# Will this change to a Trainium2 kernel pass its check?

The kernel runs 4 model parts in a row (deberta, fastc, griffin, zamba) on the 8 cores of one Trainium2 chip. It is written with Tile and Bass and kept as a source tree under src/, which a build step joins into one file. The check builds it, runs it in the instruction-level simulator with the race detector on, and compares the outputs with a reference. The source before the change passes.

## The change

~~~diff
--- a/src/common/stream.py
+++ b/src/common/stream.py
@@ -10,7 +10,7 @@
         nc, sem, slot, count = self.k.nc, self.sem[i % SLOTS], self.slots[i % SLOTS], before
         for kind, at, pitch, src in parts:
             if kind == "b":
-                pieces = [(slot[16 * r : 16 * r + 16, at : at + src.shape[2]], src[r]) for r in range(8)]
+                pieces = [(slot[:, at : at + src.shape[2]], src)]
             else:
                 src = src.rearrange("c p n -> p c n") if kind == "a" else src.rearrange("(c p) n -> p c n", p=128)
                 start = at // pitch * pitch
--- a/src/deberta/attention.py
+++ b/src/deberta/attention.py
@@ -10,7 +10,11 @@
             counts.append(heads.scale(k, counts[-1], 0, H, 0, k["mix"], T))
         if h == 10:
             counts.append(heads.turn_back(k, counts[-1], H, 0, k["mix"], k["mixT"], k["rev"], bias, T))
-    heads.attend(k, 0, H, k["keys"], k["values"], k["qT"], pair("p"), pair("pt"), pair("s"), lambda h: k[f"pos{h // 3}"][0:T, h % 3, :], T, between)
+    def pos(h):
+        if h in (3, 6, 9):
+            k.nc.vector.wait_ge(k.got[4 + h // 3], 48)
+        return k[f"pos{h // 3}"][0:T, h % 3, :]
+    heads.attend(k, 0, H, k["keys"], k["values"], k["qT"], pair("p"), pair("pt"), pair("s"), pos, T, between)
     for i, (lo, w) in enumerate(HALVES):
         begin_rows(k, k.bank(i)[0:T, 0:w], k["x16"][0:T, lo : lo + w], k["row_bo"][:, lo : lo + w], k["ident"])
     n = heads.scale(k, counts[-1], 0, H, 1, k["mix"], T)
--- a/src/deberta/config.py
+++ b/src/deberta/config.py
@@ -8,6 +8,6 @@
 FF = 3072
 EPS = 1e-5
 FIRST = 0
-WK, WV, WQ, WO, UP, DOWN = 0, 1, 2, 3, 4, 8
+WK, WQ, WV, WO, UP, DOWN = 0, 1, 2, 3, 4, 8
 HALVES = ((0, 512), (512, 256))
 
--- a/src/deberta/load.py
+++ b/src/deberta/load.py
@@ -15,12 +15,10 @@
     for name, src in ROWS:
         nc.scalar.dma_start(out=k[name][:], in_=k.ins["deberta_" + src].rearrange("(o f) -> o f", o=1)).then_inc(k.got[3], 16)
     done[(k.got[3], 16 * len(ROWS))] = [k[name][:] for name, _ in ROWS]
-def load_bias(k, done):
+def load_bias(k, j):
     nc, flat = k.nc, k.ins["deberta_pos_bias"]
-    for j in range(4):
-        for row, n, first in windows(k.pid_sp):
-            at = flat[3 * j : 3 * j + 3, bass.ds(768 - n - first, 768)]
-            src = bass.AP(tensor=at.tensor, offset=at.offset, ap=[[1, n], [1535, 3], [1, 768]])
-            nc.sync.dma_start(out=k[f"pos{j}"][T - row - n : T - row, :, :], in_=src).then_inc(k.got[4 + j], 16)
-        done[(k.got[4 + j], 48)] = [k[f"pos{j}"][:]]
+    for row, n, first in windows(k.pid_sp):
+        at = flat[3 * j : 3 * j + 3, bass.ds(768 - n - first, 768)]
+        src = bass.AP(tensor=at.tensor, offset=at.offset, ap=[[1, n], [1535, 3], [1, 768]])
+        nc.sync.dma_start(out=k[f"pos{j}"][T - row - n : T - row, :, :], in_=src).then_inc(k.got[4 + j], 16)
 
--- a/src/deberta/plan.py
+++ b/src/deberta/plan.py
@@ -30,7 +30,7 @@
 MAIN = "x16 qT s0 s1 p0 p1 pt0 pt1 mix mixT norm x1T wide_gm wide_bm row_gm row_bm row_bo row_bdown hidT keys values pos0 pos1 pos2 pos3 y0"
 def loads(ins):
     w = lambda n: ins["deberta_w_" + n]
-    out = [[("", 0, D, w(n)[:, :])] for n in ("k", "v", "q", "o")]
+    out = [[("", 0, D, w(n)[:, :])] for n in ("k", "q", "v", "o")]
     out += [[("", 0, D, w("up")[:, D * j : D * j + D])] for j in range(4)]
     out += [[("", 0, D, w("down")[D * j : D * j + D, :])] for j in range(4)]
     return out
--- a/src/deberta/qkv.py
+++ b/src/deberta/qkv.py
@@ -29,7 +29,7 @@
         mm.then_inc(k.pe, 1)
         out.append(ps)
     return out
-def keys_values(k, n, ws, done):
+def keys(k, n, ws, done):
     p, a, v, g = n
     nc = k.nc
     nc.tensor.wait_ge(k.dve, v - 1)
@@ -40,18 +40,21 @@
         bias = k["cols0"][:, m].unsqueeze(2).to_broadcast([128, 3, OWN])
         nc.vector.wait_ge(k.pe, p + half + 1)
         nc.vector.tensor_tensor(out=k["keys_own"][:, m, :], in0=ps, in1=bias, op=ALU.add).then_inc(k.dve, 1)
+    done[(k.dve, v + 2)] = [k["keys_own"][:]]
+    return p + 2, a, v + 2, g
+def values(k, n, ws, done):
+    p, a, v, g = n
+    nc, w = k.nc, ws.view(FIRST + WV, C, D)
     nc.tensor.wait_ge(ws.sem[WV], 16)
-    w = ws.view(FIRST + WV, C, D)
     for i, (lo, width) in enumerate(((0, 512), (512, 256))):
         ps = k.bank(2 + i)[0:OWN, 0:width]
         for c in range(C):
             mm = nc.tensor.matmul(ps, lhsT=k["xT"][:, c, EDGE : EDGE + OWN], rhs=w[:, c, lo : lo + width], start=c == 0, stop=c == C - 1)
         mm.then_inc(k.pe, 1)
-        nc.scalar.wait_ge(k.pe, p + 3 + i)
+        nc.scalar.wait_ge(k.pe, p + 1 + i)
         nc.scalar.copy(out=k["values_own"][0:OWN, lo : lo + width], in_=ps).then_inc(k.act, 1)
-    done[(k.dve, v + 2)] = [k["keys_own"][:]]
     done[(k.act, a + 2)] = [k["values_own"][:]]
-    return p + 4, a + 2, v + 2, g
+    return p + 2, a + 2, v, g
 def queries(k, n, ws):
     p, a, v, g = n
     nc, b8 = k.nc, k["stat"][:, 56:62]
--- a/src/schedule.py
+++ b/src/schedule.py
@@ -52,21 +52,26 @@
 def deberta(k, ws):
     nc, loads = k.nc, d_plan.loads(k.ins)
     with section(k, "d_keys") as done:
-        for i in range(3):
-            ws.load(i, loads[i], done)
+        ws.load(0, loads[0], done)
+        ws.load(1, loads[1], done)
         k.pid_act, k.pid_sp = nc.scalar.partition_id(), nc.sync.partition_id()
         d_load.load_rows(k, done)
-        d_load.load_bias(k, done)
+        d_load.load_bias(k, 0)
+        done[(k.got[4], 48)] = [k["pos0"][:]]
+        ws.load(2, loads[2], done)
         n = build_consts(k)
         n = d_qkv.turn_x(k, n)
-        n = d_qkv.keys_values(k, n, ws, done)
+        n = d_qkv.keys(k, n, ws, done)
         n = d_qkv.queries(k, n, ws)
+        n = d_qkv.values(k, n, ws, done)
         f_load.load_small(k, done)
         close(k, done, n, "ident twice rev ones ones32 half cols0 stat x16 xT qT vrows vrows2 w0 w1 w2 banks0 banks1 banks2 banks3")
     gather(k, k["keys"][:], k["keys_own"][:].rearrange("p m t -> p (m t)"), "R p f -> S p R f")
     gather(k, k["values"][:], k["values_own"][0:96, :], "R (c i) f -> S (R i) c f", c=6)
     with section(k, "d_main") as done:
         nc.sync.wait_ge(k.scored, 1)
+        for j in range(1, 4):
+            d_load.load_bias(k, j)
         for i in range(3, 12):
             ws.load(i, loads[i], done)
         load_rows(k, k["vrows2"], g_load.rows(k) + z_load.rows(k), k.got[3])
@@ -132,8 +137,6 @@
         close(k, done, n, f_plan.MAIN + " g_diaga g_diagb cols2 ident twice ones half stat w0 w3 w4 banks0 banks1 banks2 banks3")
     gather(k, k["g_h"][:], k["g_hs"][:], "R p c t -> S p R c t")
     scatter(k, k["g_x1"][:], k["g_xs"][:], "R p S t -> S p R t")
-    gather(k, k["y1all"][:, :], k["y1"][4:100, :], "R p f -> S (R p) f")
-    k.nc.sync.dma_start(out=k.outs[1][:, :], in_=k["y1all"][:, :])
 def griffin(k, ws):
     with section(k, "g_in") as done:
         n = g_inproj.branches(k, (0, 0, 0, 0), ws, done)
@@ -142,7 +145,9 @@
         n = z_fold.fold_in(k, n, ws, (*z_fold.PG, *z_fold.U[0:2]))
         close(k, done, n, "g_h g_upa g_upb g_diaga g_diagb g_sidea g_sideb cols2 g_c half w6 w7 w8 banks0 banks1 banks2")
     gather(k, k["g_ub"][:], k["g_ucb"][0:32, :], "R (b i) t -> S (R i) b t", b=2)
-    gather(k, k["g_ua"][:], k["g_uca"][:], "R p t -> S p R t")
+    receive(k, send(k, k["g_ua"][:], k["g_uca"][:], "R p t -> S p R t"), hold=True)
+    gather(k, k["y1all"][:, :], k["y1"][4:100, :], "R p f -> S (R p) f")
+    k.nc.scalar.dma_start(out=k.outs[1][:, :], in_=k["y1all"][:, :])
     with section(k, "g_recur") as done:
         n = g_gates.gates(k, (0, 0, 0, 0), ws)
         n = g_gates.recur(k, n, done)
~~~

## Review

The diff moves bias loads, the value projection and the y1all gather, and merges the eight pieces of a kind b part into one transfer. This look opens src/schedule.py to see which sections, gathers and semaphores surround the moved lines, and how section, close, gather, send and receive come into that file.

~~~text
$ cat -n src/schedule.py | sed -n '1,80p'
1	from concourse import bass
2	from src.common import exchange
3	from src.common.arena import BF, Kit
4	from src.common.consts import build_consts, place_consts
5	from src.common.exchange import gather, receive, scatter, send
6	from src.common.section import close, section
7	from src.common.stream import Stream
8	from src.common.vectors import load_rows, turn_rows
9	from src.deberta import attention as d_attention
10	from src.deberta import ffn as d_ffn
11	from src.deberta import load as d_load
12	from src.deberta import plan as d_plan
13	from src.deberta import qkv as d_qkv
14	from src.fastc import attention as f_attention
15	from src.fastc import conv as f_conv
16	from src.fastc import ffn as f_ffn
17	from src.fastc import finish as f_finish
18	from src.fastc import load as f_load
19	from src.fastc import plan as f_plan
20	from src.fastc import qkv as f_qkv
21	from src.fastc.config import F1DOWN, F1UP, F2DOWN, F2UP
22	from src.griffin import gates as g_gates
23	from src.griffin import handover as g_handover
24	from src.griffin import inproj as g_inproj
25	from src.griffin import load as g_load
26	from src.griffin import mlp as g_mlp
27	from src.griffin import outproj as g_outproj
28	from src.griffin import plan as g_plan
29	from src.zamba import fold as z_fold
30	from src.zamba import inproj as z_inproj
31	from src.zamba import load as z_load
32	from src.zamba import outproj as z_outproj
33	from src.zamba import plan as z_plan
34	from src.zamba import ssd as z_ssd
35	LANDING = ("keys", "values", "f_keys", "f_values", "g_h", "g_x1", "g_ua", "g_ub", "g_sa", "g_sb", "g_x2", "g_ss8", "g_hid0", "g_hid1", "g_hid2", "z_x", "z_v0", "z_v1", "z_ss", "y3all")
36	def run(tc, ins, outs, stack):
37	    k = Kit(tc, ins, outs, stack)
38	    place_consts(k)
39	    ws = Stream(k)
40	    d_plan.place(k)
41	    f_plan.place(k)
42	    g_plan.place(k)
43	    z_plan.place(k)
44	    for i in range(3):
45	        k.t[f"y{i}all"] = k.nc.dram_tensor(f"y{i}all", list(outs[i].shape), BF)
46	    stack.enter_context(tc.manual_schedule())
47	    with exchange.open_exchange(k, [k[n] for n in (*LANDING, "y0all", "y1all", "y2all")]):
48	        y0 = deberta(k, ws)
49	        fastc(k, ws, y0)
50	        y2 = griffin(k, ws)
51	        zamba(k, ws, y2)
52	def deberta(k, ws):
53	    nc, loads = k.nc, d_plan.loads(k.ins)
54	    with section(k, "d_keys") as done:
55	        for i in range(3):
56	            ws.load(i, loads[i], done)
57	        k.pid_act, k.pid_sp = nc.scalar.partition_id(), nc.sync.partition_id()
58	        d_load.load_rows(k, done)
59	        d_load.load_bias(k, done)
60	        n = build_consts(k)
61	        n = d_qkv.turn_x(k, n)
62	        n = d_qkv.keys_values(k, n, ws, done)
63	        n = d_qkv.queries(k, n, ws)
64	        f_load.load_small(k, done)
65	        close(k, done, n, "ident twice rev ones ones32 half cols0 stat x16 xT qT vrows vrows2 w0 w1 w2 banks0 banks1 banks2 banks3")
66	    gather(k, k["keys"][:], k["keys_own"][:].rearrange("p m t -> p (m t)"), "R p f -> S p R f")
67	    gather(k, k["values"][:], k["values_own"][0:96, :], "R (c i) f -> S (R i) c f", c=6)
68	    with section(k, "d_main") as done:
69	        nc.sync.wait_ge(k.scored, 1)
70	        for i in range(3, 12):
71	            ws.load(i, loads[i], done)
72	        load_rows(k, k["vrows2"], g_load.rows(k) + z_load.rows(k), k.got[3])
73	        z_load.load_small(k, k.got[3])
74	        done[(k.got[3], 16 * 27)] = [k["vrows2"][:], k["z_wdt"][:], k["z_heads"][:]]
75	        n = d_attention.attend(k, (0, 0, 0, 0))
76	        n = d_ffn.project(k, n, ws)
77	        f_plan.load_behind_deberta(k, ws, done, n)
78	        n = d_ffn.normed(k, n)
79	        n = f_load.turn_small(k, n)
80	        n = d_ffn.ffn(k, n, ws)
~~~

The lines show d_keys, d_main and the two landing gathers, and where k.scored is waited on by sync. Lines 81 to 160, with fastc, the start of griffin and the place that now holds the y1all gather, are what this look opens: what else uses k.outs and the queue there?

~~~text
$ cat -n src/schedule.py | sed -n '81,160p'
81	        close(k, done, n, d_plan.MAIN + " " + f_plan.PREPARED + " ident rev ones half cols0 stat banks0 banks1 banks2 banks3")
82	    return send(k, k["y0all"][:, :], k["y0"][4:100, :], "R p f -> S (R p) f")
83	def fastc(k, ws, y0):
84	    with section(k, "f_first") as done:
85	        nc, loads = k.nc, g_plan.loads(k.ins)
86	        n = f_ffn.first_norm(k, (0, 0, 0, 0))
87	        n = f_ffn.half_step(k, n, 24, ws, "f1", F1UP, F1DOWN, k["y0"])
88	        n = f_load.diagonals(k, n)
89	        for i in range(2):
90	            nc.sync.wait_ge(k.upped, 32 + 8 * i)
91	            ws.load(24 + i, loads[i], done)
92	        nc.sync.wait_ge(k.pe, n[0])
93	        ws.load(26, loads[2], done)
94	        ws.load(27, loads[3], done)
95	        n = f_ffn.normed(k, n, 6, True, "a")
96	        n = f_qkv.qkv(k, n, ws, done)
97	        nc.sync.wait_ge(k.pe, n[0])
98	        ws.load(28, loads[4], done)
99	        n = turn_rows(k, n, k["vrows2"], k["cols2"], 7)
100	        n = g_load.constants(k, n)
101	        close(k, done, n, f_plan.FIRST_PART + " vrows2 cols2 g_c ident twice ones half stat w5 banks0 banks1 banks2 banks3")
102	    receive(k, y0, hold=True)
103	    k.nc.scalar.dma_start(out=k.outs[0][:, :], in_=k["y0all"][:, :])
104	    gather(k, k["f_keys"][:], k["f_keys_own"][:].rearrange("p m t -> p (m t)"), "R p f -> S p R f")
105	    gather(k, k["f_values"][:], k["f_values_own"][0:96, :], "R (c i) f -> S (R i) c f", c=6)
106	    with section(k, "f_main") as done:
107	        k.nc.gpsimd.memset(k["fu2"][:], 0.0).then_inc(k.pool, 1)
108	        n = f_attention.attend(k, (0, 0, 0, 1), ws)
109	        z_loads = z_plan.loads(k)
110	        nc.sync.wait_ge(k.pe, n[0])
111	        ws.load(29, loads[5], done)
112	        n = f_ffn.normed(k, n, 0, False, "c")
113	        n = f_conv.gated(k, n, ws)
114	        nc.sync.wait_ge(k.pe, n[0])
115	        ws.load(30, z_loads[0], done)
116	        n = f_conv.convolve(k, n, ws)
117	        nc.sync.wait_ge(k.pe, n[0])
118	        ws.load(31, z_loads[1], done)
119	        n = f_ffn.normed(k, n, 1, False, "f2")
120	        n = f_ffn.half_step(k, n, 40, ws, "f2", F2UP, F2DOWN, k["fx"])
121	        n = g_load.fold_in(k, n, ws)
122	        n = g_load.diagonals(k, n)
123	        n = g_load.fold_mlp(k, n, ws)
124	        for i in range(2):
125	            nc.sync.wait_ge(k.upped, 48 + 8 * i)
126	            ws.load(32 + i, z_loads[2 + i], done)
127	        nc.sync.wait_ge(k.pe, n[0])
128	        for i in range(2):
129	            ws.load(34 + i, z_loads[4 + i], done)
130	        n = f_finish.finish(k, n)
131	        n = g_handover.prepare(k, n, done)
132	        close(k, done, n, f_plan.MAIN + " g_diaga g_diagb cols2 ident twice ones half stat w0 w3 w4 banks0 banks1 banks2 banks3")
133	    gather(k, k["g_h"][:], k["g_hs"][:], "R p c t -> S p R c t")
134	    scatter(k, k["g_x1"][:], k["g_xs"][:], "R p S t -> S p R t")
135	    gather(k, k["y1all"][:, :], k["y1"][4:100, :], "R p f -> S (R p) f")
136	    k.nc.sync.dma_start(out=k.outs[1][:, :], in_=k["y1all"][:, :])
137	def griffin(k, ws):
138	    with section(k, "g_in") as done:
139	        n = g_inproj.branches(k, (0, 0, 0, 0), ws, done)
140	        k.nc.sync.wait_ge(k.pe, n[0])
141	        ws.load(36, z_plan.loads(k)[6], done)
142	        n = z_fold.fold_in(k, n, ws, (*z_fold.PG, *z_fold.U[0:2]))
143	        close(k, done, n, "g_h g_upa g_upb g_diaga g_diagb g_sidea g_sideb cols2 g_c half w6 w7 w8 banks0 banks1 banks2")
144	    gather(k, k["g_ub"][:], k["g_ucb"][0:32, :], "R (b i) t -> S (R i) b t", b=2)
145	    gather(k, k["g_ua"][:], k["g_uca"][:], "R p t -> S p R t")
146	    with section(k, "g_recur") as done:
147	        n = g_gates.gates(k, (0, 0, 0, 0), ws)
148	        n = g_gates.recur(k, n, done)
149	        n = z_load.constants(k, n)
150	        n = z_fold.fold_in(k, n, ws, (*z_fold.U[2:], *z_fold.Z[0:1]))
151	        names = " ".join(f"g_{x}{t}" for x in ("u", "uc", "keep", "ti", "root", "trail", "side") for t in "ab")
152	        close(k, done, n, names + " w1 g_c z_heads z_headf z_eps z_skip z_tri z_diag ident cols2 w7 w8 w9 w10 banks0 banks1")
153	    gather(k, k["g_sb"][:], k["g_gsb"][0:32, :], "R (b i) t -> S (R i) b t", b=2)
154	    gather(k, k["g_sa"][:], k["g_gsa"][:], "R p t -> S p R t")
155	    with section(k, "g_out") as done:
156	        n = g_outproj.project(k, (0, 0, 0, 0), ws, done)
157	        close(k, done, n, "g_sa g_sb g_x1 g_x2T g_sq g_c cols2 ones ones32 w2 banks3")
158	    gather(k, k["g_x2"][:], k["g_x2b"][:], "R p t -> S p R t")
159	    gather(k, k["g_ss8"][:], k["g_ssrow"][:], "R p t -> S (R p) t")
160	    for m in range(3):
~~~

Next is src/common/section.py, named on line 6 of schedule.py: what do section and close order, and how does the done dictionary become a wait?

~~~text
$ cat -n src/common/section.py | sed -n '1,70p'
1	from contextlib import contextmanager
2	@contextmanager
3	def section(k, name):
4	    done = {}
5	    with k.tc.tile_critical(name=name, done=done):
6	        yield done
7	def close(k, done, n, names):
8	    tensors = [k[name] for name in names.split()]
9	    for sem, count in zip((k.pe, k.act, k.dve, k.pool), n):
10	        if count:
11	            done.setdefault((sem, count), []).extend(t[:] for t in tensors)
~~~

A first hazard is the count on k.got[5] to k.got[7], whose increments move into d_main, while those of k.got[4] stay in d_keys. Which lines increment or wait on k.got, and which wait on or clear k.scored?

~~~text
$ grep -rnE 'got\[|scored|sem_clear|clear\(' src
src/deberta/load.py:11:        nc.scalar.dma_start(out=k["x16"][row : row + n, :], in_=x[bass.ds(first, n), :]).then_inc(k.got[0], 16)
src/deberta/load.py:14:        nc.scalar.dma_start(out=k["vrows"][at : at + src.shape[0], :], in_=src).then_inc(k.got[1], 16)
src/deberta/load.py:16:        nc.scalar.dma_start(out=k[name][:], in_=k.ins["deberta_" + src].rearrange("(o f) -> o f", o=1)).then_inc(k.got[3], 16)
src/deberta/load.py:17:    done[(k.got[3], 16 * len(ROWS))] = [k[name][:] for name, _ in ROWS]
src/deberta/load.py:24:            nc.sync.dma_start(out=k[f"pos{j}"][T - row - n : T - row, :, :], in_=src).then_inc(k.got[4 + j], 16)
src/deberta/load.py:25:        done[(k.got[4 + j], 48)] = [k[f"pos{j}"][:]]
src/deberta/qkv.py:10:    nc.tensor.wait_ge(k.got[0], 48)
src/deberta/qkv.py:16:    nc.tensor.wait_ge(k.got[1], 96)
src/schedule.py:69:        nc.sync.wait_ge(k.scored, 1)
src/schedule.py:72:        load_rows(k, k["vrows2"], g_load.rows(k) + z_load.rows(k), k.got[3])
src/schedule.py:73:        z_load.load_small(k, k.got[3])
src/schedule.py:74:        done[(k.got[3], 16 * 27)] = [k["vrows2"][:], k["z_wdt"][:], k["z_heads"][:]]
src/common/arena.py:22:        for name in ("scored", "topped", "exped", "turned", "copied0", "copied1", "mixed", "upped", "acted"):
src/common/heads.py:17:        mm.then_inc(k.scored, 1)
src/common/heads.py:20:        nc.vector.wait_ge(k.scored, q + h + 1)
src/fastc/load.py:12:    load = lambda out, src: nc.scalar.dma_start(out=out, in_=src).then_inc(k.got[2], 16)
src/fastc/load.py:26:    done[(k.got[2], SMALL)] = [k[name][:] for name in ("vrows1", "f_rows", "edge", "fropein")]
~~~

The grep showed that k.scored is raised in heads.py line 17 alone and that got[4] to got[7] are raised only in load.py line 24. A second hazard is the longer life of y1. This look asks where src/fastc/plan.py places y1.

~~~text
$ cat -n src/fastc/plan.py | sed -n '1,70p'
1	from src.common.arena import BF, F32, GB, LAST, WORK
2	from src.fastc.config import BLOCKS, C, D, FF, FIRST, OWN, ROWS, T, TAPS
3	def place(k):
4	    k.place_all(LAST + 2560, [("rope", (128, 4, T), F32), ("rot", (128, 128), BF), ("fropein", (128, 2, 32), BF), ("frope4", (128, 2, 4, 32), BF)])
5	    k.place("f_rows", (128, 2, D), BF, LAST + 5248)
6	    k.place_all(GB, [("f_keys", (128, 8, C * OWN), BF), ("f_values", (128, BLOCKS, D), BF), ("f_diag", (128, TAPS * C, 128), BF)])
7	    end = k.place_all(WORK, OWN_TENSORS)
8	    assert end <= LAST, end - WORK
9	OWN_TENSORS = [
10	    ("fx", (128, D), BF),
11	    ("ftmp", (128, D), F32),
12	    ("fnorm", (128, D), BF),
13	    ("fhT", (128, C, T), BF),
14	    ("fhid", (128, FF // 128, T), BF),
15	    ("fraw", (128, 2, C, T), BF),
16	    ("ft1", (128, C, T), F32),
17	    ("ft2", (128, C, T), F32),
18	    ("f_qT", (128, C, T), BF),
19	    ("f_keys_own", (128, C, OWN), BF),
20	    ("f_values_own", (128, D), BF),
21	    ("fu", (128, C, T), BF),
22	    ("fu2", (128, C, T), BF),
23	    ("fsig", (128, C, T), F32),
24	    ("fmix", (128, D), BF),
25	    ("fmixT", (128, C, T), BF),
26	    ("wide_g", (128, D), F32),
27	    ("wide_b", (128, D), F32),
28	    ("f_p0", (128, 768), BF),
29	    ("f_p1", (128, 768), BF),
30	    ("f_pt0", (128, BLOCKS, T), BF),
31	    ("f_pt1", (128, BLOCKS, T), BF),
32	    ("y1", (128, D), BF),
33	]
34	PREPARED = "vrows1 fropein frope4 cols1 rope rot"
35	FIRST_PART = "y0 fx fnorm fhT fhid fraw ft1 ft2 f_qT f_diag f_rows cols1 rope rot"
36	MAIN = "fx ftmp fnorm fhT fhid f_qT fu fu2 fsig fmix fmixT wide_g wide_b f_p0 f_p1 f_pt0 f_pt1 y1 f_keys f_values f_diag f_rows edge cols1"
37	def row(k, name):
38	    i = ROWS.index(name)
39	    at = 32 * (i % 3)
40	    return k["f_rows"][at : at + 1, i // 3, :]
41	def loads(ins):
42	    w = lambda n: ins["fastc_w_" + n]
43	    n = C * D
44	    out = [[("", 0, 1024, w("f1up")[:, 1024 * j : 1024 * j + 1024])] for j in range(2)]
45	    out += [[("", 0, D, w("f1down")[1024 * j : 1024 * j + 1024, :])] for j in range(2)]
46	    out += [[("", 0, D, w("q")[:, :]), ("", n, D, w("k")[:, :])], [("", 0, D, w("v")[:, :]), ("", n, D, w("o")[:, :])]]
47	    out += [[("", 0, 1024, w("pw1")[:, :])], [("", 0, D, w("pw2")[:, :])]]
48	    out += [[("", 0, 1024, w("f2up")[:, 1024 * j : 1024 * j + 1024])] for j in range(2)]
49	    out += [[("", 0, D, w("f2down")[1024 * j : 1024 * j + 1024, :])] for j in range(2)]
50	    return out
51	def load_behind_deberta(k, ws, done, n):
52	    nc, parts = k.nc, loads(k.ins)
53	    for i in range(3):
54	        ws.load(FIRST + i, parts[i], done)
55	    nc.sync.wait_ge(k.pe, n[0])
56	    ws.load(FIRST + 3, parts[3], done, 16)
57	    for j in range(4):
58	        nc.sync.wait_ge(k.upped, 6 * j + 6)
59	        ws.load(FIRST + 4 + j, parts[4 + j], done, 16)
60	    nc.sync.wait_ge(k.pe, n[0] + 5)
61	    for j in range(4):
62	        ws.load(FIRST + 8 + j, parts[8 + j], done, 16)
~~~

The same question from the other side: src/griffin/plan.py, imported on line 28 of schedule.py, places the griffin tiles. What are their offsets, which of them lie on y1, and what source does a part of kind b have?

~~~text
$ cat -n src/griffin/plan.py | sed -n '1,70p'
1	from src.common.arena import BF, F32, GA, GB, LAST, WORK
2	from src.griffin.config import A, B, CH, FF, KC, N, PART, TAPS
3	def place(k):
4	    k.place_all(GA, [("g_h", (128, 8, 4, PART), BF), ("g_sa", (128, 8, N), BF), ("g_sb", (128, 2, N), BF), ("g_x1", (128, 8, PART), BF)])
5	    k.place_all(GB, [("g_ua", (128, 8, N), BF), ("g_ub", (128, 2, N), BF)])
6	    k.place_all(GB, [("g_x2", (128, 8, N), BF), ("g_ss8", (8, N), F32), ("g_hid2", (128, 8, N), BF)])
7	    k.place_all(GA, [("g_hid0", (128, 8, N), BF), ("g_hid1", (128, 8, N), BF)])
8	    top = k.place_all(WORK + 34304, [("g_diaga", (128, TAPS, A), BF), ("g_diagb", (128, TAPS, B), BF), ("g_hs", (128, 4, PART), BF), ("g_xs", (128, 8, PART), BF), ("g_c", (128, 16), F32)])
9	    assert top <= LAST, top - WORK
10	    end = k.place_all(WORK, OWN_TENSORS)
11	    assert end <= WORK + 34304, end - WORK
12	    k.place_all(WORK + 2 * 1056 + 4 * 1024, MLP_TENSORS)
13	    k.place_all(LAST - 2048, [("y2T", (128, N), BF), ("y2rows", (128, 4, 128), BF)])
14	OWN_TENSORS = [
15	    ("g_upa", (128, N + 4), BF),
16	    ("g_upb", (128, N + 4), BF),
17	    ("g_sidea", (128, N), BF),
18	    ("g_sideb", (128, N), BF),
19	    ("g_uca", (128, N), BF),
20	    ("g_ucb", (128, N), BF),
21	    ("g_keepa", (128, N), F32),
22	    ("g_keepb", (128, N), F32),
23	    ("g_tia", (128, N), F32),
24	    ("g_tib", (128, N), F32),
25	    ("g_roota", (128, N), F32),
26	    ("g_rootb", (128, N), F32),
27	    ("g_traila", (128, N), BF),
28	    ("g_trailb", (128, N), BF),
29	    ("g_gsa", (128, N), BF),
30	    ("g_gsb", (128, N), BF),
31	    ("g_x2T", (128, N), F32),
32	    ("g_x2b", (128, N), BF),
33	    ("g_sq", (128, N), BF),
34	    ("g_ssrow", (1, N), F32),
35	]
36	MLP_TENSORS = [("g_rs", (128, N), F32), ("g_gate", (128, N), F32), ("g_gel", (128, N), F32), *[(f"g_hid{m}own", (128, N), BF) for m in range(3)]]
37	def channel_rows(at, w, pitch):
38	    by_core = w.rearrange("(r a) n -> r a n", a=CH)
39	    out = [("a", at, pitch, by_core[:, 0:A, :])]
40	    return out + [("b", at + (8 + i) * pitch, pitch, by_core[:, A + 16 * i : A + 16 * i + 16, :]) for i in range(2)]
41	def loads(ins):
42	    w = lambda n: ins["griffin_w_" + n][:, :]
43	    out = [[("", 0, A, w("u")[:, 0:A]), ("", 8 * A, A, w("y")[:, 0:A]), ("", 16 * A, 2 * B, w("u")[:, A:CH]), ("", 16 * A + B, 2 * B, w("y")[:, A:CH])]]
44	    r, i = w("r"), w("i")
45	    at = 2 * KC * A
46	    out += [channel_rows(0, r[:, 0:A], A) + channel_rows(KC * A, i[:, 0:A], A) + channel_rows(at, r[:, A:CH], 2 * B) + channel_rows(at + B, i[:, A:CH], 2 * B)]
47	    out += [channel_rows(0, w("o"), 128)]
48	    out += [[("", 0, FF, w("mgate"))], [("", 0, FF, w("mup"))], [("", 0, 128, w("mdown"))]]
49	    return out
~~~

Which zamba tiles lie in that range?

~~~text
$ cat -n src/zamba/plan.py | sed -n '1,70p'
1	from concourse import bass
2	from src.common.arena import BF, F32, GA, GB, LAST, WORK
3	from src.zamba.config import CH, E, H, N, OWN, TAPS, TILES
4	def place(k):
5	    k.place_all(LAST + 5248 + 2048, [("z_wdt", (128, 16, H), BF), ("z_heads", (128, 3, H), BF)])
6	    k.place_all(GB, [("z_x", (128, 8, N), BF), ("y3all", (128, 8, 2, OWN), BF)])
7	    k.place_all(GA, [("z_v0", (128, 8, 2, N), BF), ("z_v1", (128, 8, 2, N), BF), ("z_ss", (128, 8, 2), F32)])
8	    k.place("z_diag", (128, TAPS * TILES, 128), BF, GA + 17920)
9	    k.place_all(WORK + 28736, [("z_tri", (128, 2, N), F32), ("z_skip", (128, H, E), BF), ("z_headf", (128, 3, H), F32), ("z_eps", (128, 2), F32)])
10	    end = k.place_all(WORK, OWN_TENSORS)
11	    assert end <= WORK + 28736, end - WORK
12	    k.place("z_m", (128, H, 384), BF, WORK)
13	OWN_TENSORS = [
14	    ("z_sq", (128, 8, N), BF),
15	    ("z_rs", (128, N), F32),
16	    ("z_gate", (128, H, N), BF),
17	    ("z_tmp", (128, H, N), F32),
18	    ("z_up", (128, TILES, N + 4), BF),
19	    ("z_val", (128, 2, CH), BF),
20	    ("z_put", (128, N), BF),
21	    ("z_get", (128, N), BF),
22	    ("z_link", (128, 384), F32),
23	    ("z_fade", (128, 2, 384), F32),
24	    ("z_own0", (128, 2, N), BF),
25	    ("z_own1", (128, 2, N), BF),
26	    ("z_ssown", (128, 2), F32),
27	    ("z_s", (128, 96), F32),
28	    ("y3", (128, 2, OWN), BF),
29	    ("z_res", (128, 2, OWN), BF),
30	]
31	def group_columns(pid):
32	    return 4096 + (pid // 4) * 128, 4352 + (pid // 4) * 128
33	def loads(k):
34	    w = lambda n: k.ins["zamba_w_" + n]
35	    pid = k.pid_sp
36	    out = [[("", i * 16 * 128, 128, w("u")[:, bass.ds(at, 128)]) for i, at in enumerate(group_columns(pid))]]
37	    u, z = w("u")[:, bass.ds(pid * CH, CH)], w("z")[:, :]
38	    out += [[("", 0, CH, a[1024 * j : 1024 * j + 1024, :])] for a in (u, z) for j in range(2)]
39	    return out + [[("", 0, OWN, w("o")[2048 * j : 2048 * j + 2048, :])] for j in range(2)]
~~~

pos1 to pos3 are guarded in the change by a wait on the vector engine inside pos. This look opens src/common/heads.py: which engine reads the value pos returns, and when does attend call pos relative to the waits already queued?

~~~text
$ cat -n src/common/heads.py | sed -n '1,75p'
1	from concourse import mybir
2	ALU = mybir.AluOpType
3	ACT = mybir.ActivationFunctionType
4	E = 64
5	N = 96
6	B = 6
7	def attend(k, q, heads, keys, values, qT, p, pt, neg, pos, T, between):
8	    nc, st = k.nc, k["stat"]
9	    per = heads // 2
10	    psum = lambda h: k.ps[h % 2][0:T, :].rearrange("p (r x) -> p r x", x=128)[:, :, 0:N]
11	    turned = lambda h: k.bank16(4 + h % 2)[:, 0 : B * T].rearrange("p (c t) -> p c t", t=T)
12	    def score(h):
13	        m, at = h // 2, E * (h % 2)
14	        for half in range(2):
15	            r = slice(4 * half, 4 * half + 4)
16	            mm = nc.tensor.matmul(psum(h)[:, r, :], lhsT=qT[at : at + E, m, :], rhs=keys[at : at + E, r, m * N : m * N + N], start=True, stop=True)
17	        mm.then_inc(k.scored, 1)
18	    def maximum(h):
19	        top = st[0:T, h : h + 1]
20	        nc.vector.wait_ge(k.scored, q + h + 1)
21	        if pos is None:
22	            op = nc.vector.tensor_reduce(out=top, in_=psum(h), axis=mybir.AxisListType.XY, op=ALU.max, negate=True)
23	        else:
24	            by_core = lambda ap: ap.rearrange("p (r x) -> p r x", x=N)
25	            op = nc.vector.tensor_tensor_reduce(
26	                out=by_core(neg[h % 2][0:T, :]), in0=psum(h), in1=by_core(pos(h)), scale=-1.0, scalar=3e38, op0=ALU.add, op1=ALU.min, accum_out=top
27	            )
28	        op.then_inc(k.topped, 1)
29	    def exponential(h):
30	        blocks = lambda ap: ap.rearrange("p r (c i) -> p r c i", i=16)
31	        src = psum(h) if pos is None else neg[h % 2][0:T, :].rearrange("p (r x) -> p r x", x=N)
32	        out = p[h % 2][0:T, :].rearrange("p (c r i) -> p r c i", c=B, r=8)
33	        nc.scalar.wait_ge(k.topped, q + h + 1)
34	        nc.scalar.activation(
35	            out=out, in_=blocks(src), func=ACT.Exp, bias=st[0:T, h : h + 1], scale=1.0 if pos is None else -1.0, accum_out=st[0:T, 16 + h : 17 + h]
36	        ).then_inc(k.exped, 1)
37	    def turn(h):
38	        nc.tensor.wait_ge(k.exped, q + h + 1)
39	        for c in range(B):
40	            mm = nc.tensor.transpose(turned(h)[:, c, :], p[h % 2][0:T, c * 128 : c * 128 + 128], k["ident"][0:T, 0:T])
41	        mm.then_inc(k.turned, 1)
42	    def mix(h):
43	        out = k.bank(6 + h // per)[0:T, (h % per) * E : (h % per) * E + E]
44	        nc.tensor.wait_ge((k.copied0, k.copied1)[h % 2], q // 2 + h // 2 + 1)
45	        for c in range(B):
46	            mm = nc.tensor.matmul(out, lhsT=pt[h % 2][:, c, :], rhs=values[:, c, h * E : h * E + E], start=c == 0, stop=c == B - 1)
47	        mm.then_inc(k.mixed, 1)
48	    score(0)
49	    score(1)
50	    maximum(0)
51	    maximum(1)
52	    exponential(0)
53	    for h in range(heads):
54	        turn(h)
55	        if h + 2 < heads:
56	            score(h + 2)
57	        if h:
58	            mix(h - 1)
59	        if h % 2 == 0:
60	            nc.vector.wait_ge(k.turned, q + h + 1)
61	            nc.vector.tensor_copy(out=pt[0][:], in_=turned(h)).then_inc(k.copied0, 1)
62	        if h + 2 < heads:
63	            maximum(h + 2)
64	        if h + 1 < heads:
65	            exponential(h + 1)
66	        if h % 2:
67	            nc.scalar.wait_ge(k.turned, q + h + 1)
68	            nc.scalar.copy(out=pt[1][:], in_=turned(h)).then_inc(k.copied1, 1)
69	        between(h)
70	    mix(heads - 1)
71	def scale(k, n, q, heads, i, mix, T):
72	    p, a, v, g = n
73	    nc, st, per = k.nc, k["stat"], heads // 2
74	    by_head = lambda ap: ap.rearrange("p (h e) -> p h e", e=E)
75	    at = per * i
~~~

pos is evaluated inside maximum on the vector engine, behind k.scored. The offset of y1 needs the sizes of the tiles before it. What does the fastc config file set?

~~~text
$ grep -rnE = src/fastc/config.py
1:D = 512
2:H = 8
3:E = 64
4:OWN = 96
5:EDGE = 4
6:T = OWN + 2 * EDGE
7:C = D // 128
8:FF = 2048
9:TAPS = 9
10:EPS = 1e-5
11:FIRST = 12
12:F1UP, F1DOWN, QK, VO, PW1, PW2, F2UP, F2DOWN = 0, 2, 4, 5, 6, 7, 8, 10
13:BLOCKS = 768 // 128
14:COLS = dict(g_f1=0, b_f1=4, g_a=8, b_a=12, b_q=16, b_k=20, b_v=24, g_c=28, b_c=32, b_pw1=36, g_dw=44, b_dw=48, g_f2=52, b_f2=56, b_f1up=60, b_f2up=76, taps=92)
15:ROWS = ("b_f1down", "b_o", "b_pw2", "b_f2down", "g_out", "b_out")
~~~

With D 512, C 4 and T 104 the rows before y1 sum to 30720, so y1 is WORK + 30720 to 31744; griffin OWN tiles end at 28736, where z_tri starts. Do z_tri, z_skip, z_headf or z_eps reach y1 with zamba's N, H and E?

~~~text
$ cat -n src/zamba/config.py | sed -n '1,30p'
1	N = 256
2	D = 2048
3	F = 1024
4	H = 4
5	E = 128
6	CH = H * E
7	TAPS = 4
8	OWN = 256
9	EPS = 1e-5
10	FIRST = 30
11	WPG, WU, WZ, WO = 0, 1, 3, 5
12	TILES = 6
13	COLS = dict(g_a=35, g_o=51, taps=83, put=99, get=103)
~~~

z_tri takes 28736 to 30784 and z_skip 30784 to 31808 past WORK, so both overwrite y1 at 30720 to 31744 in g_recur. Where do docs say what a section waits for at entry?

~~~text
$ grep -rnE 'tile_critical|same (number of elements|shape|element)|balanc|shapes? (may|must|differ)|overlapping (bytes|address|memory)' docs
(library or docs, not printed)
~~~

The grep pointed to docs/trainium-docs/programming-models/02-tile.md for section rules. This look asks what the engines of a section wait for, and what done= changes for pos1 to pos3, y1 and semaphore resets.

~~~text
$ cat -n docs/trainium-docs/programming-models/02-tile.md | sed -n '84,163p'
(library or docs, not printed)
~~~

02-tile.md says that, with done=, an instruction inside a section is held by Tile until work from before the section on its tensors is done, that tensors placed by alloc_sbuf_tensor_at on shared bytes under different names are aliases, ordered at the edges of a body, and that values listed in done= are counted from the entry of the section. Whether two and three dimensions may be paired in a DMA stays open. The lines read for bias waits, got counts, y1 bytes and queue order show ordering. Does the check on the changed kernel agree?

## Verdict

1. The change delays pos1 to pos3, swaps Q and V loads, merges kind b pieces, and moves the y1 gather behind a held g_ua receive.
2. Bias: done listed got[4 + j] at 48 before. Now vector waits for 48 at heads 3, 6 and 9; heads.py line 25 reads pos on vector, and MAIN lists pos0 to pos3. got[5] to got[7] rise in load.py alone, so they stand at 0 when d_main begins. Sync waits for scored, raised by score(0), which needs no later bias.
3. Q and V: indices and loads swap together. values waits for p + 1 + i and uses banks 2 and 3.
4. y1 lies at WORK + 30720 to 31744. Griffin OWN tiles end at 28736; g_diaga starts at 34304. z_tri (28736 to 30784) and z_skip (to 31808) overwrite y1 in g_recur. By 02-tile.md lines 153 and 154, in a section with done=, body instructions wait for earlier work on aliases that alloc_sbuf_tensor_at placed under different names, so the send goes first.
5. Queues: each core sends g_ub and g_ua before its held wait, and ACT's output copy comes after g_in; no cycle shows in these lines.
6. Kind b: pairing a two-dimensional destination with a three-dimensional source remains open, a likely minor refusal risk; element order agrees. This weighs most, and likely passes.

Forecast: passes.

## The check

~~~text
tile_stack_deberta_fastc_griffin_zamba.py: 40 modules, 1798 lines
Relative error of output 0 in the simulator: 3.781e-03
Relative error of output 1 in the simulator: 5.708e-03
Relative error of output 2 in the simulator: 8.512e-03
Relative error of output 3 in the simulator: 9.633e-03
1 passed
~~~

## What the pass rests on

The check printed a pass with four relative errors below 0.01, so the shape question of kind b is settled as accepted. What does the run report when the vector wait in pos is taken away?

In src/deberta/attention.py, pos makes the vector engine wait for got[4 + h // 3] at 48, so the three transfers into pos1, pos2 or pos3 precede the reads of heads.py line 25. load_bias now runs in d_main with no done key for got[5] to got[7], and 02-tile.md line 118 says that Tile puts no waits of its own between the instructions of a section's body. Without this wait nothing read so far orders the sync transfers before the vector reads; the kernel should fail with a race on pos1.

~~~diff
--- a/src/deberta/attention.py
+++ b/src/deberta/attention.py
@@ -11,8 +11,6 @@
         if h == 10:
             counts.append(heads.turn_back(k, counts[-1], H, 0, k["mix"], k["mixT"], k["rev"], bias, T))
     def pos(h):
-        if h in (3, 6, 9):
-            k.nc.vector.wait_ge(k.got[4 + h // 3], 48)
         return k[f"pos{h // 3}"][0:T, h % 3, :]
     heads.attend(k, 0, H, k["keys"], k["values"], k["qT"], pair("p"), pair("pt"), pair("s"), pos, T, between)
     for i, (lo, w) in enumerate(HALVES):
~~~

The build succeeds and the run stops in deberta attention at head 3: likely a RaceCondition between a sync transfer into pos1 and the vector read, less likely a report of uninitialized pos1 bytes.

~~~text
tile_stack_deberta_fastc_griffin_zamba.py: 40 modules, 1796 lines
E   concourse.bass_interp.WorkerRaceCondition: Worker process crashed during simulation: 1 (exit code 1), 2 (exit code 1), 3 (exit code 1), 4 (exit code 1), 5 (exit code 1), 6 (exit code 1), 7 (exit code 1), 8 (exit code 1)
E   Worker 1 raised bass_rust.RaceCondition: Single-core race (core 0)
E   READ(timed_kernel/pos1_119) without proper synchronization with prior op WRITE(timed_kernel/pos1_119) that updates got5 to 16, but this READ only waited on got5 >= 0. The prior op is SDMA packets on HWDGE queue of SP (qSPDynamicHW) engines 0,1,2,3,4,5,6,7,8,9,10,11,12,13,14,15 (#6 on engine 0).
E   Prior Instruction I-460 :  SP DMACopy out=[dt.bfloat16@timed_kernel/pos1_119_set+9216:[[2304, 96], [768, 3], [1, 768]], R64[SP_bcreg0_lo:SP_bcreg0_hi]] in=[dt.bfloat16@deberta_pos_bias_set:R[SP_tmp_3899][[1, 96], [1535, 3], [1, 768]], R64[SP_bcreg0_lo:SP_bcreg0_hi]] queue=qSPDynamicHW mode=Copy oob_is_err=True cce_op=AluOpType.bypass single_packet=False ant_dge_precooked=True  update:S[got5]+=16 layer=timed_kernel
E   Current Instruction I-547 : DVE TENSOR_TENSOR_REDUCE_ADD_MIN wait:S[scored]>=4 out=[dt.float32@timed_kernel/s1_137_set:[[768, 104], [1, 768]], dt.float32@timed_kernel/stat_126_set+3:[[64, 104], [1, 1]]] in=[dt.float32@banks1_set:[[1024, 104], [128, 8], [1, 96]], dt.bfloat16@timed_kernel/pos1_119_set:[[2304, 104], [1, 768]], 300000000000000000000000000000000000000, -1] isa_opcode=174 verify=True op_name=TENSOR_TENSOR_REDUCE_ADD_MIN rd1_en=True subdim=0 shape=CustomDveShape.TTSS imm2=0.0 row=1 perf_max=0 stateful=False  layer=timed_kernel
E   Prior WRITE AP: PhysicalAccessPattern(ap=[[2304, 96], [768, 3], [1, 768]], offset=9216, dtype=dt.bfloat16, dynamic_ap_info=None, memref='timed_kernel/pos1_119', memsetref='timed_kernel/pos1_119_set', shape_register=None, bass_ap=None)
E   Current READ AP: PhysicalAccessPattern(ap=[[2304, 104], [1, 768]], offset=0, dtype=dt.bfloat16, dynamic_ap_info=None, memref='timed_kernel/pos1_119', memsetref='timed_kernel/pos1_119_set', shape_register=None, bass_ap=None)
E   Shadow view of prior WRITE:238
E   Shadow view of current READ:282
E   Prior Instruction Traceback:
E     File "test_sim_stack_deberta_fastc_griffin_zamba.py", line 1161, in test_tile_stack_deberta_fastc_griffin_zamba
E       _rtest()
E     File "test_sim_stack_deberta_fastc_griffin_zamba.py", line 867, in test_tile_stack_deberta_fastc_griffin_zamba
E       _ret = tile_stack_deberta_fastc_griffin_zamba_kernel(tc, ins, outs)
E     File "src/main.py:11, in tile_stack_deberta_fastc_griffin_zamba_kernel
E       schedule__run(tc, ins, outs, stack)
E     File "src/schedule.py:48, in schedule__run
E       y0 = schedule__deberta(k, ws)
E     File "src/schedule.py:74, in schedule__deberta
E       deberta_load__load_bias(k, j)
E     File "src/deberta/load.py:23, in deberta_load__load_bias
E       nc.sync.dma_start(out=k[f"pos{j}"][deberta_config__T - row - n : deberta_config__T - row, :, :], in_=src).then_inc(k.got[4 + j], 16)
E   Current Instruction Traceback:
E     File "test_sim_stack_deberta_fastc_griffin_zamba.py", line 1161, in test_tile_stack_deberta_fastc_griffin_zamba
E       _rtest()
E     File "test_sim_stack_deberta_fastc_griffin_zamba.py", line 867, in test_tile_stack_deberta_fastc_griffin_zamba
E       _ret = tile_stack_deberta_fastc_griffin_zamba_kernel(tc, ins, outs)
E     File "src/main.py:11, in tile_stack_deberta_fastc_griffin_zamba_kernel
E       schedule__run(tc, ins, outs, stack)
E     File "src/schedule.py:48, in schedule__run
E       y0 = schedule__deberta(k, ws)
E     File "src/schedule.py:80, in schedule__deberta
E       n = deberta_attention__attend(k, (0, 0, 0, 0))
E     File "src/deberta/attention.py:15, in deberta_attention__attend
E       common_heads__attend(k, 0, deberta_config__H, k["keys"], k["values"], k["qT"], pair("p"), pair("pt"), pair("s"), pos, deberta_config__T, between)
E     File "src/common/heads.py:63, in common_heads__attend
E       maximum(h + 2)
E     File "src/common/heads.py:25, in maximum
E       op = nc.vector.tensor_tensor_reduce(
E     File "concourse/bass.py", line 1006, in tensor_tensor_reduce
...
E     File "concourse/bass.py", line 1227, in custom_op
E   caused by RuntimeError: in instruction I-547: OpDebugInfo(OpDebugInfoData { op_name: None, tensorizer_id: None, filename: Some("tile_stack_deberta_fastc_griffin_zamba.py"), lineno: Some(290), bass_funcname: Some("common_heads__attend.<locals>.maximum"), kernel_name: Some("test_tile_stack_deberta_fastc_griffin_zamba:timed_kernel"), 
E   (The other workers' errors are in this exception's `raised`, and on stderr.)
1 failed
~~~

## Why

In the changed kernel, src/deberta/load.py fills pos1 to pos3 on the sync queue inside d_main, and each of the three transfers per tile raises its got semaphore by 16. In src/deberta/attention.py, pos makes the vector engine wait for 48 at heads 3, 6 and 9, before the read in src/common/heads.py line 25. With that wait the check passed; without it, worker 1 raised RaceCondition: the DVE read of pos1 had waited only for got5 >= 0 after an SP transfer. Of the bias tiles the report names pos1 alone; no run isolates pos2, pos3, the y1 gather, the Q and V swap or the merged kind b pieces. In these runs, pos1 held where got[5] at 48, as a done key or a vector wait, stood between its transfers and its read, and failed where neither did.

Read before the verdict: src/schedule.py:1-80, src/schedule.py:81-160, src/common/section.py:1-70, src/fastc/plan.py:1-70, src/griffin/plan.py:1-70, src/zamba/plan.py:1-70, src/common/heads.py:1-75, src/zamba/config.py:1-30, docs/trainium-docs/programming-models/02-tile.md:84-163.
